# Will this change to a Trainium2 kernel pass its check?

The kernel runs 3 model parts in a row (nomic, lumina, bloom560) on the 8 cores of one Trainium2 chip. It is written with Tile and Bass and kept as a source tree under src/, which a build step joins into one file. The check builds it, runs it in the instruction-level simulator with the race detector on, and compares the outputs with a reference. The source before the change passes.

## The change

~~~diff
--- a/src/lumina/ffn.py
+++ b/src/lumina/ffn.py
@@ -43,12 +43,13 @@
         k.free[bank] = act.do([done], nc.scalar.copy, part[:, :, o : o + 2, :].rearrange("p r o j -> p o r j"), src)
         next(side, None)
     k.t[f"l_hid_free{q % 2}"] = done
-def rows(k, q, by_pe=False):
+def rows(k, q, pe_bank=None):
     nc, pe, act, dve = k.nc, k.pe, k.act, k.dve
-    parts, yT, x = k.at(f"l_sum{q}"), k.at("l_yT"), k.at("l_res")[:, :, 32 * q : 32 * q + 32]
-    if by_pe:
-        total = k.bank(3)[:, 0:384]
-        pe.wait(k.free[3])
+    parts, yT, x = k.at(f"l_sum{q}"), k.at(f"l_yT{q % 2}"), k.at("l_res")[:, :, 32 * q : 32 * q + 32]
+    bank = pe_bank or 3
+    if pe_bank:
+        total = k.bank(bank)[:, 0:384]
+        pe.wait(k.free[bank])
         for r in range(8):
             inst = nc.tensor.matmul(total, k.ident, parts[:, r, :], start=r == 0, stop=r == 7)
         done = pe.tick(inst)
@@ -62,16 +63,17 @@
             done = dve.do([dve.now], nc.vector.tensor_tensor, s[:, n, :], s[:, n, :], s[:, m, :], ADD)
             yield
     gate = mod(k, 5).unsqueeze(2).to_broadcast([128, KB, 32])
-    k.free[3] = done = dve.do([done, k.free[3]], nc.vector.tensor_tensor, k.at("l_y")[:], total.rearrange("p (b j) -> p b j", b=KB), gate, MUL)
+    k.free[bank] = done = dve.do([done, k.free[bank], k.t.get("l_y")], nc.vector.tensor_tensor, k.at("l_y")[:], total.rearrange("p (b j) -> p b j", b=KB), gate, MUL)
     yield
-    ready = dve.do([done], nc.vector.tensor_tensor, yT[:], k.at("l_y")[:], x, ADD)
+    ready = k.t["l_y"] = dve.do([done, k.t.get(f"l_yT{q % 2}")], nc.vector.tensor_tensor, yT[:], k.at("l_y")[:], x, ADD)
     yield
     for half in range(2):
         yield
-        ps = k.bank(3, BF)[0:32, 0:768]
-        pe.wait(ready, k.free[3])
+        ps = k.bank(bank, BF)[0:32, 0:768]
+        pe.wait(ready, k.free[bank])
         for i in range(6):
             inst = nc.tensor.transpose(ps[:, 128 * i : 128 * i + 128], yT[:, 6 * half + i, :], k.ident)
         lane, copy = (act, nc.scalar.copy) if half else (dve, nc.vector.tensor_copy)
-        ready = k.free[3] = lane.do([pe.tick(inst)], copy, k.at(f"l_rows{q}")[:, 768 * half : 768 * half + 768], ps)
+        k.t[f"l_yT{q % 2}"] = pe.tick(inst)
+        ready = k.free[bank] = lane.do([k.t[f"l_yT{q % 2}"]], copy, k.at(f"l_rows{q}")[:, 768 * half : 768 * half + 768], ps)
 
--- a/src/lumina/plan.py
+++ b/src/lumina/plan.py
@@ -25,7 +25,7 @@
     over = {**pack(tail["l_tanh0"].at, ("l_mT", (128, KB, OWN), BF), ("l_sq", (128, KB, OWN), BF)), **pack(tail["l_h0"].at, ("l_xb", (128, KB, OWN), BF))}
     assert tail["l_hid1"].end <= attn["b_keys"].at and tail["l_res"].end <= at
     down = pack(attn["b_keys"].at, *((f"l_part{i}", (128, 8, KB, 32), BF) for i in range(2)))
-    last = pack(tail["l_c"].at, ("l_y", (128, KB, 32), F32), ("l_yT", (128, KB, 32), BF))
+    last = pack(tail["l_c"].at, ("l_y", (128, KB, 32), F32), ("l_yT0", (128, KB, 32), BF), ("l_yT1", (128, KB, 32), BF))
     sums = pack(tail["l_hid1"].end, ("l_s", (128, 4, KB * 32), F32))
     return {**front, **attn, **tail, **over, **down, **last, **sums}
 def loads_mod(ins):
--- a/src/schedule.py
+++ b/src/schedule.py
@@ -105,7 +105,7 @@
     ex.send("sum2", flat(k.at("l_part0")))
     ex.send_to_first({"y1_0": k.at("l_rows0")[:]})
     with section(k, "lumina_ffn3"):
-        side = both(l_ffn.rows(k, 1), after(12, l_ffn.rows(k, 2)), after(9, b_ffn.steps(k)))
+        side = both(l_ffn.rows(k, 1), after(9, b_ffn.steps(k)))
         l_ffn.hidden(k, 3, side)
         l_ffn.down(k, 3, side)
     ex.send("sum3", flat(k.at("l_part1")))
@@ -113,11 +113,11 @@
         for _ in side:
             pass
     ex.send("b_parts", k.at("b_part")[:])
-    ex.send_to_first({f"y1_{q}": k.at(f"l_rows{q}")[:] for q in (1, 2)}, lambda: [store_y1(k, ex, q) for q in range(3)])
+    ex.send_to_first({"y1_1": k.at("l_rows1")[:]}, lambda: [store_y1(k, ex, q) for q in range(2)])
     with section(k, "lumina_rows3"):
-        for _ in l_ffn.rows(k, 3, by_pe=True):
+        for _ in both(l_ffn.rows(k, 2, 2), l_ffn.rows(k, 3, 3)):
             pass
-    ex.send_to_first({"y1_3": k.at("l_rows3")[:]}, lambda: store_y1(k, ex, 3))
+    ex.send_to_first({f"y1_{q}": k.at(f"l_rows{q}")[:] for q in (2, 3)}, lambda: [store_y1(k, ex, q) for q in (2, 3)])
     with section(k, "bloom_final"):
         final.run(k)
     k.nc.scalar.dma_start(k.outs[2][:, :], k.at("b_y2")[:])
~~~

## Review

The change moves rows for chunk 2 of lumina beside rows for chunk 3, splits l_yT into two tiles and moves y1_2 from the send of y1_1 to that of y1_3. This read of src/lumina/ffn.py is to show how rows, hidden and down use banks, tiles and waits before the change.

~~~text
$ cat -n src/lumina/ffn.py | sed -n '1,80p'
1	from src.common.names import ADD, BF, MUL, TANH
2	from src.lumina.config import FB, KB
3	from src.lumina.mod import mod
4	def take(k):
5	    units = {n: [k.stream.take(f"l_{n}", *([None] if n == "down" else [])) for _ in range(3)] for n in ("gate", "up", "down")}
6	    k.t["l_units"] = units
7	    k.t["l_gate"], k.t["l_up"] = (lambda b, f, n=n: units[n][b // 4][:, b % 4, f * 128 : f * 128 + 128] for n in ("gate", "up"))
8	    k.t["l_down"] = lambda b, o: units["down"][o // 4][:, b, o % 4 * 128 : o % 4 * 128 + 128]
9	def hidden(k, q, side):
10	    nc, pe, act, dve = k.nc, k.pe, k.act, k.dve
11	    x, hid = k.at(f"l_h2_{q}")[:].rearrange("p r (b j) -> p b r j", b=KB), k.at(f"l_hid{q % 2}")
12	    act_free = k.t.get(f"l_hid_free{q % 2}")
13	    for f in range(FB):
14	        i = f % 2
15	        banks, done = (4 + i, 6 + i), []
16	        tanh, silu = k.at(f"l_tanh{i}"), k.at(f"l_silu{i}")
17	        for bank, w in zip(banks, (k.t["l_gate"], k.t["l_up"])):
18	            ps = k.bank(bank)[:, 0:256]
19	            pe.wait(k.free[bank])
20	            for b in range(KB):
21	                inst = nc.tensor.matmul(ps, w(b, f), x[:, b], start=b == 0, stop=b == KB - 1)
22	            done.append(pe.tick(inst))
23	            if bank == banks[0]:
24	                t = act.do([done[0], k.t.get(f"l_tanh{i}")], nc.scalar.activation, tanh[:], ps, TANH, scale=0.5)
25	                s = k.free[bank] = k.t[f"l_tanh{i}"] = dve.do([t], nc.vector.scalar_tensor_tensor, silu[:], tanh[:], 1.0, ps, ADD, MUL)
26	            next(side, None)
27	        if (q, f) == (3, FB - 1):
28	            for unit in k.t["l_units"]["gate"] + k.t["l_units"]["up"]:
29	                k.stream.release(unit, done[1])
30	        k.free[banks[1]] = k.t["l_hid"] = dve.do([s, done[1], act_free], nc.vector.scalar_tensor_tensor, hid[:, f, :], silu[:], 0.5, ps, MUL, MUL)
31	def down(k, q, side):
32	    nc, pe, act = k.nc, k.pe, k.act
33	    part, hid = k.at(f"l_part{q % 2}"), k.at(f"l_hid{q % 2}")
34	    pe.wait(k.t["l_hid"], *(unit.ready for unit in k.t["l_units"]["down"]))
35	    for o in range(0, KB, 2):
36	        bank = 4 + o // 2 % 4
37	        pe.wait(k.free[bank])
38	        for i in range(2):
39	            for b in range(FB):
40	                inst = nc.tensor.matmul(k.bank(bank)[:, 256 * i : 256 * i + 256], k.t["l_down"](b, o + i), hid[:, b, :], start=b == 0, stop=b == FB - 1)
41	        done = pe.tick(inst)
42	        src = k.bank(bank).rearrange("p (o r j) -> p o r j", o=2, r=8)
43	        k.free[bank] = act.do([done], nc.scalar.copy, part[:, :, o : o + 2, :].rearrange("p r o j -> p o r j"), src)
44	        next(side, None)
45	    k.t[f"l_hid_free{q % 2}"] = done
46	def rows(k, q, by_pe=False):
47	    nc, pe, act, dve = k.nc, k.pe, k.act, k.dve
48	    parts, yT, x = k.at(f"l_sum{q}"), k.at("l_yT"), k.at("l_res")[:, :, 32 * q : 32 * q + 32]
49	    if by_pe:
50	        total = k.bank(3)[:, 0:384]
51	        pe.wait(k.free[3])
52	        for r in range(8):
53	            inst = nc.tensor.matmul(total, k.ident, parts[:, r, :], start=r == 0, stop=r == 7)
54	        done = pe.tick(inst)
55	    else:
56	        s = k.at("l_s")
57	        total = s[:, 0, :]
58	        for n in range(4):
59	            dve.do([], nc.vector.tensor_tensor, s[:, n, :], parts[:, n, :], parts[:, n + 4, :], ADD)
60	            yield
61	        for n, m in ((0, 2), (1, 3), (0, 1)):
62	            done = dve.do([dve.now], nc.vector.tensor_tensor, s[:, n, :], s[:, n, :], s[:, m, :], ADD)
63	            yield
64	    gate = mod(k, 5).unsqueeze(2).to_broadcast([128, KB, 32])
65	    k.free[3] = done = dve.do([done, k.free[3]], nc.vector.tensor_tensor, k.at("l_y")[:], total.rearrange("p (b j) -> p b j", b=KB), gate, MUL)
66	    yield
67	    ready = dve.do([done], nc.vector.tensor_tensor, yT[:], k.at("l_y")[:], x, ADD)
68	    yield
69	    for half in range(2):
70	        yield
71	        ps = k.bank(3, BF)[0:32, 0:768]
72	        pe.wait(ready, k.free[3])
73	        for i in range(6):
74	            inst = nc.tensor.transpose(ps[:, 128 * i : 128 * i + 128], yT[:, 6 * half + i, :], k.ident)
75	        lane, copy = (act, nc.scalar.copy) if half else (dve, nc.vector.tensor_copy)
76	        ready = k.free[3] = lane.do([pe.tick(inst)], copy, k.at(f"l_rows{q}")[:, 768 * half : 768 * half + 768], ps)
~~~

The lines show rows using bank 3 and shared tiles l_y, l_yT and l_res, with hidden and down on banks 4 to 7. This read of src/schedule.py is to show which sections run before the changed sections, and what after does.

~~~text
$ cat -n src/schedule.py | sed -n '1,80p'
1	from src.bloom import attend as b_attend
2	from src.bloom import cache, final, first, setup
3	from src.bloom import ffn as b_ffn
4	from src.common import consts, heads
5	from src.common.arena import SLAB
6	from src.common.core import Core
7	from src.common.exchange import Exchange
8	from src.common.names import BF
9	from src.common.plan import loads, whole
10	from src.common.section import section
11	from src.common.warm import warm
12	from src.lumina import attend as l_attend
13	from src.lumina import ffn as l_ffn
14	from src.lumina import fold, mod, z
15	from src.lumina import inputs as l_inputs
16	from src.lumina import oproj as l_oproj
17	from src.lumina import qkv as l_qkv
18	from src.nomic import attend, ffn, inputs, oproj, output, qkv
19	def nomic(k, ex):
20	    with section(k, "nomic_qkv"):
21	        inputs.load_weights(k)
22	        inputs.load(k)
23	        k.nc.scalar.preload_act_table_set(k.EXP_LN)
24	        consts.fill(k)
25	        consts.load(k)
26	        heads.fill(k)
27	        k.stream.feed()
28	        warm(k, 7, 14)
29	        qkv.run(k)
30	        consts.table(k, 4)
31	        mod.silu(k)
32	        k.nc.scalar.preload_act_table_set(k.EXP_LN)
33	        fold.fill(k)
34	    with section(k, "nomic_attention"):
35	        attend.run(k)
36	    ex.send("n_mix", k.at("n_send")[:])
37	    with section(k, "modulation"):
38	        mod.product(k, 5)
39	    ex.send("mod", k.at("l_own")[:])
40	    with section(k, "nomic_tail"):
41	        heads.clear_max(k)
42	        warm(k, 7, 8)
43	        oproj.run(k)
44	        ffn.run(k)
45	        k.nc.scalar.preload_act_table_set(k.EXP_LN)
46	        z.run(k)
47	    ex.send("z", k.at("l_z")[:].rearrange("p b c -> p (b c)"))
48	    with section(k, "nomic_rows"):
49	        l_inputs.load(k)
50	        fold.bias(k, 6)
51	        l_inputs.tables(k)
52	        output.run(k)
53	        warm(k, 7, 22)
54	    store_own_y0(k)
55	def lumina(k, ex):
56	    with section(k, "lumina_qkv"):
57	        l_qkv.run(k)
58	    ex.send_to_first({"y0": k.at("n_y0")[:].rearrange("p h c -> p (h c)")}, lambda: store_y0(k, ex))
59	    ex.next_group()
60	    with section(k, "lumina_attention"):
61	        setup.load(k)
62	        setup.constants(k)
63	        cache.load(k)
64	        l_attend.run(k)
65	    ex.send("l_mix", k.at("l_mix")[:])
66	    with section(k, "lumina_oproj"):
67	        setup.run(k, 1)
68	        l_oproj.run(k)
69	    for q in range(4):
70	        with section(k, f"lumina_h{q}"):
71	            l_oproj.quarter(k, q)
72	        ex.send(f"h2_{q}", k.at(f"l_h{q}")[:].rearrange("p b j -> p (b j)"))
73	    ex.send("x16", k.at("b_x16")[:].rearrange("p b t -> p (b t)"))
74	    with section(k, "bloom_keys"):
75	        cache.keys(k, range(8, 16), 2, act_only=True)
76	        warm(k, 4, 8)
77	def after(n, side):
78	    for _ in range(n):
79	        yield
80	    yield from side
~~~

The change to src/lumina/plan.py adds a second l_yT tile to the pack that begins at l_c's start. This read is to show the offsets and neighbours around l_c and the last pack: which tiles lie after l_yT0 and whether l_yT1 reaches into another live tile.

~~~text
$ cat -n src/lumina/plan.py | sed -n '1,60p'
1	from src.common.arena import end, pack
2	from src.common.names import BF, F32
3	from src.common.stream import matrix
4	from src.lumina.config import KB, KT, OWN
5	def persist(at):
6	    return pack(
7	        at, ("l_cond", (128, 2, 12), F32), ("l_c12", (128, 12), BF), ("l_own", (128, 9), F32), ("l_mod", (128, 8, 9), F32), ("l_scale", (128, 2, 12), F32),
8	        ("l_shift", (128, 12), BF), ("l_xT", (128, 6, OWN), BF), ("l_ln", (128, OWN), F32), ("l_r", (128, OWN), F32),
9	    )
10	def folded(at):
11	    return pack(at, ("l_w", (128, 6, 576), BF), ("l_wt", (128, 576), F32), ("l_bias", (128, 576), BF), ("l_ones", (128, 128), BF))
12	def work(heads, at):
13	    front = pack(
14	        at, ("l_c6", (128, 6, OWN), F32), ("l_sq6", (128, 6, OWN), BF), ("l_z", (128, 6, OWN), BF),
15	        ("l_cos", (128, KT, 32), BF), ("l_sin", (128, KT, 32), BF), ("l_gain", (128, 2, 64), BF), ("l_tabs", (128, 2, 2, KT, 64), BF),
16	        *((f"l_{n}{i}", s, t) for i in range(2) for n, s, t in (
17	            ("raw", (128, 6, 64), BF), ("ra", (128, 6, 64), BF), ("rb", (128, 6, 64), BF), ("rot", (128, 6, 64), BF),
18	            ("sqh", (128, 6, 64), BF), ("ss", (128, 6), F32), ("lnh", (128, 6), F32), ("rs", (128, 6), F32))),
19	    )
20	    attn = pack(at, ("l_pT0", (128, KT, 512), BF), ("l_pT1", (128, KT, 512), BF), ("b_keys", (128, 16, 2, 4, 64), BF))
21	    tail = pack(
22	        heads, ("l_res", (128, KB, OWN), F32), *((f"l_h{q}", (128, KB, 32), BF) for q in range(4)), ("l_c", (128, KB, OWN), F32),
23	        *((f"l_{n}{i}", (128, 256), F32) for i in range(2) for n in ("tanh", "silu")), *((f"l_hid{i}", (128, 4, 256), BF) for i in range(2)),
24	    )
25	    over = {**pack(tail["l_tanh0"].at, ("l_mT", (128, KB, OWN), BF), ("l_sq", (128, KB, OWN), BF)), **pack(tail["l_h0"].at, ("l_xb", (128, KB, OWN), BF))}
26	    assert tail["l_hid1"].end <= attn["b_keys"].at and tail["l_res"].end <= at
27	    down = pack(attn["b_keys"].at, *((f"l_part{i}", (128, 8, KB, 32), BF) for i in range(2)))
28	    last = pack(tail["l_c"].at, ("l_y", (128, KB, 32), F32), ("l_yT", (128, KB, 32), BF))
29	    sums = pack(tail["l_hid1"].end, ("l_s", (128, 4, KB * 32), F32))
30	    return {**front, **attn, **tail, **over, **down, **last, **sums}
31	def loads_mod(ins):
32	    w = ins["lumina_w_mod"]
33	    return [("l_wmod", (128, 4, 384), [(0, w[u * 512 : u * 512 + 512, c * 384 : c * 384 + 384])]) for c in range(3) for u in range(3)]
34	def loads(ins):
35	    qkv = []
36	    for u in range(4):
37	        rows = slice(u * 384, u * 384 + 384)
38	        qkv.append(("l_qkv", (128, 3, 576), [(192 * i, ins[f"lumina_w_{n}"][rows, :]) for i, n in enumerate("kqv")]))
39	    ffn = [unit for n in ("gate", "up", "down") for unit in matrix(f"l_{n}", ins[f"lumina_w_{n}"], 4, 512)]
40	    return qkv, matrix("l_o", ins["lumina_w_o"], 4, 512), ffn
~~~

The lines of src/lumina/plan.py pack l_y and one l_yT from l_c's start, and the diff packs l_yT1 behind l_yT0. This read of the rest of src/schedule.py is to show what both does and which sections surround lumina_ffn3.

~~~text
$ cat -n src/schedule.py | sed -n '77,156p'
77	def after(n, side):
78	    for _ in range(n):
79	        yield
80	    yield from side
81	def both(*sides):
82	    while [side for side in sides if next(side, side) is not side]:
83	        yield
84	def lumina_ffn_and_bloom(k, ex):
85	    with section(k, "lumina_ffn0"):
86	        l_ffn.take(k)
87	        side = first.steps(k)
88	        l_ffn.hidden(k, 0, side)
89	        l_ffn.down(k, 0, side)
90	    ex.send("b_part0", k.at("b_part0")[:].rearrange("p b t -> p (b t)"))
91	    ex.send("sum0", flat(k.at("l_part0")))
92	    side = after(8, b_attend.steps(k))
93	    with section(k, "lumina_ffn1"):
94	        l_ffn.hidden(k, 1, side)
95	        l_ffn.down(k, 1, side)
96	    ex.send("sum1", flat(k.at("l_part1")))
97	    ex.next_group()
98	    with section(k, "lumina_ffn2"):
99	        rows = l_ffn.rows(k, 0)
100	        l_ffn.hidden(k, 2, both(side, rows))
101	        l_ffn.down(k, 2, both(side, rows))
102	        for _ in both(side, rows):
103	            pass
104	    ex.send("b_mix", k.at("b_mix")[:])
105	    ex.send("sum2", flat(k.at("l_part0")))
106	    ex.send_to_first({"y1_0": k.at("l_rows0")[:]})
107	    with section(k, "lumina_ffn3"):
108	        side = both(l_ffn.rows(k, 1), after(12, l_ffn.rows(k, 2)), after(9, b_ffn.steps(k)))
109	        l_ffn.hidden(k, 3, side)
110	        l_ffn.down(k, 3, side)
111	    ex.send("sum3", flat(k.at("l_part1")))
112	    with section(k, "bloom_parts"):
113	        for _ in side:
114	            pass
115	    ex.send("b_parts", k.at("b_part")[:])
116	    ex.send_to_first({f"y1_{q}": k.at(f"l_rows{q}")[:] for q in (1, 2)}, lambda: [store_y1(k, ex, q) for q in range(3)])
117	    with section(k, "lumina_rows3"):
118	        for _ in l_ffn.rows(k, 3, by_pe=True):
119	            pass
120	    ex.send_to_first({"y1_3": k.at("l_rows3")[:]}, lambda: store_y1(k, ex, 3))
121	    with section(k, "bloom_final"):
122	        final.run(k)
123	    k.nc.scalar.dma_start(k.outs[2][:, :], k.at("b_y2")[:])
124	    for q in range(4):
125	        k.nc.scalar.dma_start(quarter(k, q)[0], k.at(f"l_rows{q}")[:])
126	def flat(part):
127	    return part[:].rearrange("p r b j -> p r (b j)")
128	def quarter(k, q):
129	    return k.outs[1][:, :].rearrange("(h r j) c -> h r j c", h=2, r=8)[q // 2, :, q % 2 * 32 : q % 2 * 32 + 32, :]
130	def store_y1(k, ex, q):
131	    k.nc.sync.dma_start(quarter(k, q)[1:], ex.outs[f"y1_{q}"].rearrange("(r j) c -> r j c", r=8)[1:])
132	def store_own_y0(k):
133	    out, y0 = k.outs[0], k.at("n_y0")
134	    for h in range(2):
135	        k.nc.scalar.dma_start(out[256 + 512 * h : 320 + 512 * h, :], y0[0:64, h, :])
136	        k.nc.scalar.dma_start(out[128 * h : 128 * h + 16, :], y0[64:80, h, :])
137	def store_y0(k, ex):
138	    rows, out = ex.outs["y0"].rearrange("(r j) (h c) -> r j h c", r=8, h=2), k.outs[0]
139	    for h in range(2):
140	        k.nc.sync.dma_start(out[320 + 512 * h : 768 + 512 * h, :].rearrange("(r j) c -> r j c", r=7), rows[1:, 0:64, h, :])
141	        k.nc.sync.dma_start(out[128 * h + 16 : 128 * h + 128, :].rearrange("(r j) c -> r j c", r=7), rows[1:, 64:80, h, :])
142	def run(tc, ins, outs):
143	    nc = tc.nc
144	    base = (nc.sbuf_base + 31) // 32 * 32
145	    dram = {name: nc.dram_tensor(name, [n, 1536], BF) for name, n in (("y0_rows", 640), *((f"y1_rows{q}", 256) for q in range(4)))}
146	    with nc.sbuf_tensor("slab", [128, SLAB // 2], BF), tc.manual_schedule():
147	        k = Core(tc, ins, outs, base, whole())
148	        k.stream.add(*loads(ins))
149	        ex = Exchange(k, dram)
150	        ex.next_group()
151	        nomic(k, ex)
152	        lumina(k, ex)
153	        lumina_ffn_and_bloom(k, ex)
154	        ex.close()
~~~

Hazards so far: l_y overwritten between rows 2 and rows 3, bank 2 shared, and l_yT1 overlapping another tile. In rows 2 and rows 3 under both, each writes l_y and yields before its l_yT add, so l_y may be overwritten. This read of src/common/core.py asks which class gives an engine its do, wait and tick.

~~~text
$ cat -n src/common/core.py | sed -n '1,80p'
1	from src.common import consts
2	from src.common.arena import Arena
3	from src.common.lanes import Lane
4	from src.common.plan import KEPT, SLOTS
5	from src.common.stream import Stream
6	class Core:
7	    EXP_LN = "natural_log_exp_and_others"
8	    def __init__(self, tc, ins, outs, base, plan):
9	        nc = tc.nc
10	        self.tc, self.nc, self.ins, self.outs = tc, nc, ins, outs
11	        self.mark = tc.alloc_semaphore("mark")
12	        self.pe, self.act, self.dve, self.pool, self.sp = (
13	            Lane(tc, e, n) for e, n in ((nc.tensor, "pe"), (nc.scalar, "act"), (nc.vector, "dve"), (nc.gpsimd, "pool"), (nc.sync, "sp"))
14	        )
15	        self.arena = Arena(nc, base, plan)
16	        self.at, self.bank, self.free = self.arena.at, self.arena.bank, self.arena.bank_free
17	        self.stream = Stream(self, SLOTS, KEPT)
18	        self.t = {}
19	    @property
20	    def ident(self):
21	        return self.at("ident")[:]
22	    @property
23	    def ones(self):
24	        return self.at("ones")[:]
25	    @property
26	    def eps(self):
27	        return {e: self.at("eps")[:, i : i + 1] for i, e in enumerate((1e-5, 1e-6))}
28	    def vec(self, name):
29	        return consts.vec(self, name)
~~~

The diff moves rows 2 onto bank 2. This read of src/bloom/ffn.py asks whether b_ffn uses bank 2 or 3 in lumina_ffn3.

~~~text
$ cat -n src/bloom/ffn.py | sed -n '1,60p'
1	from src.bloom.config import KB
2	from src.bloom.norm import norm
3	from src.common.linear import Weights, project
4	from src.common.names import ADD, BF, MUL, TANH
5	def product(k, name, units, bank, rhs, nk, nb, ready):
6	    ps = k.bank(bank)[:, 0 : nb * 16].rearrange("p (b t) -> p b t", b=nb)
7	    k.pe.wait(k.free[bank], *ready)
8	    per = nb // units
9	    for u in range(units):
10	        w = Weights(k, name, 1, nk, per * 128)
11	        w.take()
12	        for i in range(per):
13	            inst = project(k, ps[:, u * per + i, :], w, i * 128, rhs, nk)
14	            if nk * (i + 1) == 16 and i + 1 < per:
15	                yield
16	        done = k.pe.tick(inst)
17	        w.release(done)
18	        if u + 1 < units:
19	            yield
20	    k.t[name] = ps, done
21	def oproj(k):
22	    nc, dve = k.nc, k.dve
23	    yield from product(k, "b_o", 4, 0, lambda i: k.at("b_every")[:, i, :], 8, KB, [])
24	    (y, done), x1 = k.t["b_o"], k.at("b_x1")
25	    k.free[0] = done = dve.do([done], nc.vector.tensor_tensor, x1[:], y, k.at("b_x")[:], ADD)
26	    done = dve.do([done], nc.vector.tensor_tensor, x1[:], x1[:], k.vec("bloom560_b_o").unsqueeze(2).to_broadcast([128, KB, 16]), ADD)
27	    cast = k.act.do([done], nc.scalar.copy, k.at("b_xb")[:], x1[:])
28	    yield
29	    yield
30	    yield from norm(k, x1, k.at("b_xb"), cast, "g_m", "b_m")
31	def hidden(k):
32	    nc, dve, act = k.nc, k.dve, k.act
33	    yield from product(k, "b_up", 2, 1, lambda i: k.at("b_hT")[:, i, :], 8, 4, [k.t["b_hT"]])
34	    u, done = k.t["b_up"]
35	    pre, cube, t = (k.at(n)[:] for n in ("b_pre", "b_cube", "b_tanh"))
36	    k.free[1] = done = dve.do([done], nc.vector.tensor_tensor, pre, u, k.vec("bloom560_b_up").unsqueeze(2).to_broadcast([128, 4, 16]), ADD)
37	    done = dve.do([done], nc.vector.tensor_tensor, cube, pre, pre, MUL)
38	    done = dve.do([done], nc.vector.tensor_scalar, cube, cube, 0.044715, 1.0, MUL, ADD)
39	    done = dve.do([done], nc.vector.tensor_tensor, cube, cube, pre, MUL)
40	    done = act.do([done], nc.scalar.activation, t, cube, TANH, scale=0.7978845608028654)
41	    done = dve.do([done], nc.vector.scalar_tensor_tensor, t, t, 1.0, pre, ADD, MUL)
42	    k.t["b_hid"] = dve.do([done], nc.vector.tensor_scalar, k.at("b_hid")[:], t, 0.5, None, MUL)
43	    yield
44	    yield
45	def down(k):
46	    yield from product(k, "b_down", 2, 0, lambda i: k.at("b_hid")[:, i, :], 4, KB, [k.t["b_hid"]])
47	    y, done = k.t["b_down"]
48	    k.free[0] = k.dve.do([done], k.nc.vector.tensor_copy, k.at("b_part")[:].rearrange("p (b t) -> p b t", b=KB), y)
49	def steps(k):
50	    yield from oproj(k)
51	    yield from hidden(k)
52	    yield from down(k)
~~~

b_ffn names banks 0 and 1 in those lines and a norm whose banks are not shown. This read of src/common/lanes.py asks whether do on one engine skips waits, and how tickets order same-engine accesses to l_y.

~~~text
$ cat -n src/common/lanes.py | sed -n '1,60p'
1	class Lane:
2	    def __init__(self, tc, engine, name):
3	        self.engine, self.name = engine, name
4	        self.sem, self.count, self.seen = tc.alloc_semaphore(name), 0, {}
5	    def tick(self, inst):
6	        inst.then_inc(self.sem, 1)
7	        self.count += 1
8	        return self, self.count
9	    def wait(self, *tickets):
10	        for ticket in tickets:
11	            source, count = ticket or (self, 0)
12	            if self.seen.get(source.name, 0) < count:
13	                self.engine.wait_ge(source.sem, count)
14	                self.seen[source.name] = count
15	    def do(self, tickets, call, *args, **kw):
16	        self.wait(*tickets)
17	        return self.tick(call(*args, **kw))
18	    @property
19	    def now(self):
20	        return self, self.count
21	class Load:
22	    def __init__(self, tc, name):
23	        self.sem, self.name, self.count = tc.alloc_semaphore(name), name, 0
24	    def tick(self, inst):
25	        inst.then_inc(self.sem, 16)
26	        self.count += 16
27	        return self, self.count
~~~

The offsets of l_c and l_yT1 need OWN and KB of lumina. This read of src/lumina/config.py asks for both values.

~~~text
$ cat -n src/lumina/config.py | sed -n '1,20p'
1	ALL8 = ("core_a", "core_b", "hbm")
2	SHARDS = {
3	    "lumina_w_mod": (None, ALL8),
4	    "lumina_b_mod": (ALL8,),
5	    "lumina_w_q": (None, ALL8),
6	    "lumina_w_k": (None, ALL8),
7	    "lumina_w_v": (None, ALL8),
8	    "lumina_w_gate": (None, ALL8),
9	    "lumina_w_up": (None, ALL8),
10	    "lumina_w_down": (ALL8,),
11	}
12	T, D, FF = 1024, 1536, 4096
13	KB = D // 128
14	FB = 4
15	HEADS = 3
16	QT = KT = 8
17	OWN = 128
18	EPS = 1e-6
~~~

The bloom norm is named in src/bloom/ffn.py line 30. This read of src/bloom/norm.py asks which banks it takes during lumina_ffn3 and bloom_parts, since rows 2 takes bank 2 behind the ticket in k.free[2].

~~~text
$ cat -n src/bloom/norm.py | sed -n '1,50p'
1	from src.bloom.config import EPS, KB
2	from src.common.names import ADD, MUL
3	from src.common.norm import Norm
4	def norm(k, x, xb, ready, gain, bias):
5	    nc, dve = k.nc, k.dve
6	    spread = lambda ap: ap.unsqueeze(2).to_broadcast([128, KB, 16])
7	    n = Norm(k, x, k.at("b_c"), k.at("b_sq"), k.at("b_ln")[:], k.at("b_r")[:], KB, 16, KB, EPS, (1, 2))
8	    for b in range(KB):
9	        n.add(b, xb[:, b, :], ready)
10	    n.deviations(ready)
11	    yield
12	    yield
13	    n.squares_of(0)
14	    t, hT = k.at("b_t"), k.at("b_hT")
15	    done = dve.do([n.centered[0]], nc.vector.tensor_tensor, t[:], n.c[:], spread(k.vec("bloom560_" + gain)), MUL)
16	    k.nc.scalar.preload_act_table_set(k.EXP_LN)
17	    r = n.rstd()
18	    done = dve.do([done, r], nc.vector.tensor_tensor, t[:], t[:], n.r.unsqueeze(1).to_broadcast([128, KB, 16]), MUL)
19	    k.t["b_hT"] = dve.do([done], nc.vector.tensor_tensor, hT[:], t[:], spread(k.vec("bloom560_" + bias)), ADD)
20	    for _ in range(3):
21	        yield
~~~

b_ffn's norm takes banks 1 and 2 (src/bloom/norm.py line 7). This read of src/common/norm.py asks which ticket it leaves in k.free for bank 2, on which rows 2 waits.

~~~text
$ cat -n src/common/norm.py | sed -n '1,50p'
1	from src.common.names import ADD, EXP, LN, MUL, SQUARE
2	class Norm:
3	    def __init__(self, k, x, c, sq, ln, r, nb, width, group, eps, banks):
4	        self.k, self.x, self.c, self.sq, self.ln, self.r = k, x, c, sq, ln, r
5	        self.nb, self.width, self.group, self.eps = nb, width, group, eps
6	        self.banks = banks
7	        self.sum, self.var = (k.bank(b)[:, 0:width] for b in banks)
8	    def add(self, b, xb, ticket):
9	        k = self.k
10	        k.pe.wait(ticket, k.free[self.banks[0]] if b == 0 else None)
11	        inst = k.nc.tensor.matmul(self.sum, k.ones, xb, start=b == 0, stop=b == self.nb - 1)
12	        self.summed = k.pe.tick(inst)
13	    def deviations(self, ready):
14	        k, n, g = self.k, self.nb * 128, self.group
15	        k.dve.wait(ready, self.summed)
16	        self.centered, self.squared = {}, {}
17	        for b in range(0, self.nb, g):
18	            mean = self.sum.unsqueeze(1).to_broadcast([128, g, self.width])
19	            self.centered[b] = k.dve.tick(k.nc.vector.scalar_tensor_tensor(self.c[:, b : b + g, :], mean, -1.0 / n, self.x[:, b : b + g, :], MUL, ADD))
20	            self.squared[b] = k.act.do([self.centered[b]], k.nc.scalar.activation, self.sq[:, b : b + g, :], self.c[:, b : b + g, :], SQUARE)
21	        k.free[self.banks[0]] = self.centered[b]
22	    def squares_of(self, b):
23	        k = self.k
24	        k.pe.wait(self.squared[b], k.free[self.banks[1]] if b == 0 else None)
25	        for i in range(b, b + self.group):
26	            inst = k.nc.tensor.matmul(self.var, k.ones, self.sq[:, i, :], start=i == 0, stop=i == self.nb - 1)
27	        self.squares = k.pe.tick(inst)
28	    def center(self, ready):
29	        self.deviations(ready)
30	        for b in range(0, self.nb, self.group):
31	            self.squares_of(b)
32	    def rstd(self):
33	        k = self.k
34	        k.act.wait(self.squares)
35	        done = k.act.tick(k.nc.scalar.activation(self.ln, self.var, LN, scale=1.0 / (self.nb * 128), bias=k.eps[self.eps]))
36	        k.free[self.banks[1]] = done
37	        k.act.wait(done)
38	        return k.act.tick(k.nc.scalar.activation(self.r, self.ln, EXP, scale=-0.5))
~~~

src/common/norm.py line 36 leaves a ticket behind the Ln reader of bank 2, which closes that hazard. Does the detector report the l_y read of rows 2 as a data race?

## Verdict

1. The change runs rows 2 (bank 2) and rows 3 (bank 3) under both in lumina_rows3. It doubles l_yT but keeps one l_y.
2. Before, rows 2 stood 12 steps behind rows 1, whose seven yields (ffn.py 58-63) precede its use of l_y, and rows 3 ran alone.
3. Now the PE path has no yield before the gate multiply. By both (schedule.py 81-83) the Vector order is: rows 2 writes l_y; rows 3 writes l_y; rows 2 reads l_y into l_yT0; rows 3 reads l_y.
4. The new guard k.t["l_y"] is set at the add. When rows 3 issues its multiply, the entry still holds the ticket of rows 1, so it does not order rows 3 behind the read of rows 2.
5. The add of rows 2 waits on its own multiply and the l_yT0 ticket. Lane.wait (lanes.py 9-14) emits no wait for the multiply of rows 3, one count later. The read follows an unwaited Vector write to the same bytes: likely a data race; without the report, chunk 2 would get the values of chunk 3.
6. Bank 2: norm.py 35-36 stores the ticket after its last reader, and rows 2 waits on it. The bank 2 hazard is closed.
7. Memory: l_y 1536 + l_yT0 768 + l_yT1 768 = 3072 bytes, inside l_c's 12*128*4 = 6144. The overlap hazard is closed against tail neighbours.

Forecast: data race.

## The check

~~~text
tile_stack_nomic_lumina_bloom560.py: 45 modules, 1607 lines
E   concourse.bass_interp.WorkerRaceCondition: Worker process crashed during simulation: 1 (exit code 1), 2 (exit code 1), 3 (exit code 1), 4 (exit code 1), 5 (exit code 1), 6 (exit code 1), 7 (exit code 1), 8 (exit code 1)
E   Worker 1 raised bass_rust.RaceCondition: Single-core race (core 0)
E   WRITE(timed_kernel/l_y_5445) without proper synchronization with prior op WRITE(timed_kernel/l_y_5445) which is DVE instruction #464, but this WRITE is only synchronized with DVE instructions through #463.
E   Prior Instruction I-6657 : DVE TensorTensor wait:S[mark]>=18 out=[dt.float32@timed_kernel/l_y_5445_set:[[384, 128], [1, 384]]] in=[dt.float32@banks2_set:[[1024, 128], [1, 384]], dt.float32@timed_kernel/l_mod_96_set+60:[[72, 128], [1, 12], [0, 32]]] op=AluOpType.mult  update:S[dve]++1 layer=timed_kernel
E   Current Instruction I-6667 : DVE TensorTensor wait:S[pe]>=523 out=[dt.float32@timed_kernel/l_y_5445_set:[[384, 128], [1, 384]]] in=[dt.float32@banks2_set+512:[[1024, 128], [1, 384]], dt.float32@timed_kernel/l_mod_96_set+60:[[72, 128], [1, 12], [0, 32]]] op=AluOpType.mult  update:S[dve]++1 layer=timed_kernel
E   Prior WRITE AP: PhysicalAccessPattern(ap=[[384, 128], [1, 384]], offset=0, dtype=dt.float32, dynamic_ap_info=None, memref='timed_kernel/l_y_5445', memsetref='timed_kernel/l_y_5445_set', shape_register=None, bass_ap=None)
E   Current WRITE AP: PhysicalAccessPattern(ap=[[384, 128], [1, 384]], offset=0, dtype=dt.float32, dynamic_ap_info=None, memref='timed_kernel/l_y_5445', memsetref='timed_kernel/l_y_5445_set', shape_register=None, bass_ap=None)
E   Shadow view of prior WRITE:1979
E   Shadow view of current WRITE:1979
E   Prior Instruction Traceback:
E     File "test_sim_stack_nomic_lumina_bloom560.py", line 1161, in test_tile_stack_nomic_lumina_bloom560
E       _rtest()
E     File "test_sim_stack_nomic_lumina_bloom560.py", line 867, in test_tile_stack_nomic_lumina_bloom560
E       _ret = tile_stack_nomic_lumina_bloom560_kernel(tc, ins, outs)
E     File "src/main.py:8, in tile_stack_nomic_lumina_bloom560_kernel
E       schedule__run(tc, ins, outs)
E     File "src/schedule.py:153, in schedule__run
E       schedule__lumina_ffn_and_bloom(k, ex)
E     File "src/schedule.py:118, in schedule__lumina_ffn_and_bloom
E       for _ in schedule__both(lumina_ffn__rows(k, 2, 2), lumina_ffn__rows(k, 3, 3)):
E     File "src/schedule.py:82, in schedule__both
E       while [side for side in sides if next(side, side) is not side]:
E     File "src/lumina/ffn.py:66, in lumina_ffn__rows
E       k.free[bank] = done = dve.do([done, k.free[bank], k.t.get("l_y")], nc.vector.tensor_tensor, k.at("l_y")[:], total.rearrange("p (b j) -> p b j", b=lumina_config__KB), gate, common_names__MUL)
E     File "src/common/lanes.py:17, in do
E       return self.tick(call(*args, **kw))
E   Current Instruction Traceback:
E     File "test_sim_stack_nomic_lumina_bloom560.py", line 1161, in test_tile_stack_nomic_lumina_bloom560
E       _rtest()
E     File "test_sim_stack_nomic_lumina_bloom560.py", line 867, in test_tile_stack_nomic_lumina_bloom560
E       _ret = tile_stack_nomic_lumina_bloom560_kernel(tc, ins, outs)
E     File "src/main.py:8, in tile_stack_nomic_lumina_bloom560_kernel
E       schedule__run(tc, ins, outs)
E     File "src/schedule.py:153, in schedule__run
E       schedule__lumina_ffn_and_bloom(k, ex)
E     File "src/schedule.py:118, in schedule__lumina_ffn_and_bloom
E       for _ in schedule__both(lumina_ffn__rows(k, 2, 2), lumina_ffn__rows(k, 3, 3)):
E     File "src/schedule.py:82, in schedule__both
E       while [side for side in sides if next(side, side) is not side]:
E     File "src/lumina/ffn.py:66, in lumina_ffn__rows
...
E     File "src/common/lanes.py:17, in do
E       return self.tick(call(*args, **kw))
E   caused by RuntimeError: in instruction I-6667: OpDebugInfo(OpDebugInfoData { op_name: None, tensorizer_id: None, filename: Some("tile_stack_nomic_lumina_bloom560.py"), lineno: Some(63), bass_funcname: Some("common_lanes__Lane.do"), kernel_name: Some("test_tile_stack_nomic_lumina_bloom560:timed_kernel"), 
E   (The other workers' errors are in this exception's `raised`, and on stderr.)
1 failed
~~~

## Finding the cause

The run answered that it is a data race on l_y, reported already at the write of rows 3 after the write of rows 2, before the read that was weighed. A pair of l_y tiles would separate the two chunks. Does the changed kernel pass once l_y is doubled and guarded by parity?

The message names WRITE of l_y after WRITE of l_y, Vector instruction I-6667 after I-6657 (#464), with order known through #463 alone. Both come from the gate multiply at src/lumina/ffn.py line 66: I-6657 reads bank 2, so it is rows 2, and I-6667 reads banks2 at +512, so it is rows 3. both (src/schedule.py 81-83) steps rows 2 to its first yield and then rows 3 to its own. The key k.t["l_y"] is set at the later add, so rows 3 still finds the ticket of rows 1 and gets no wait for the multiply of rows 2. The line of the change that sets it off is src/schedule.py line 118, both over rows 2 and rows 3, while the plan kept a single l_y.

~~~diff
--- a/src/lumina/ffn.py
+++ b/src/lumina/ffn.py
@@ -63,9 +63,10 @@
             done = dve.do([dve.now], nc.vector.tensor_tensor, s[:, n, :], s[:, n, :], s[:, m, :], ADD)
             yield
     gate = mod(k, 5).unsqueeze(2).to_broadcast([128, KB, 32])
-    k.free[bank] = done = dve.do([done, k.free[bank], k.t.get("l_y")], nc.vector.tensor_tensor, k.at("l_y")[:], total.rearrange("p (b j) -> p b j", b=KB), gate, MUL)
+    y = f"l_y{q % 2}"
+    k.free[bank] = done = dve.do([done, k.free[bank], k.t.get(y)], nc.vector.tensor_tensor, k.at(y)[:], total.rearrange("p (b j) -> p b j", b=KB), gate, MUL)
     yield
-    ready = k.t["l_y"] = dve.do([done, k.t.get(f"l_yT{q % 2}")], nc.vector.tensor_tensor, yT[:], k.at("l_y")[:], x, ADD)
+    ready = k.t[y] = dve.do([done, k.t.get(f"l_yT{q % 2}")], nc.vector.tensor_tensor, yT[:], k.at(y)[:], x, ADD)
     yield
     for half in range(2):
         yield
--- a/src/lumina/plan.py
+++ b/src/lumina/plan.py
@@ -25,7 +25,7 @@
     over = {**pack(tail["l_tanh0"].at, ("l_mT", (128, KB, OWN), BF), ("l_sq", (128, KB, OWN), BF)), **pack(tail["l_h0"].at, ("l_xb", (128, KB, OWN), BF))}
     assert tail["l_hid1"].end <= attn["b_keys"].at and tail["l_res"].end <= at
     down = pack(attn["b_keys"].at, *((f"l_part{i}", (128, 8, KB, 32), BF) for i in range(2)))
-    last = pack(tail["l_c"].at, ("l_y", (128, KB, 32), F32), ("l_yT0", (128, KB, 32), BF), ("l_yT1", (128, KB, 32), BF))
+    last = pack(tail["l_c"].at, *((f"l_{n}{i}", (128, KB, 32), t) for n, t in (("y", F32), ("yT", BF)) for i in range(2)))
     sums = pack(tail["l_hid1"].end, ("l_s", (128, 4, KB * 32), F32))
     return {**front, **attn, **tail, **over, **down, **last, **sums}
 def loads_mod(ins):
~~~

The kernel should pass: rows 2 writes l_y0 and rows 3 writes l_y1, each behind the ticket of the earlier chunk of its parity. The four tiles take 2*1536 + 2*768 = 4608 bytes of the 6144 of l_c. An unseen fault in the merged sends is less likely.

~~~text
tile_stack_nomic_lumina_bloom560.py: 45 modules, 1608 lines
Relative error of output 0 in the simulator: 3.199e-03
Relative error of output 1 in the simulator: 3.839e-03
Relative error of output 2 in the simulator: 5.302e-03
1 passed
~~~

The fix was run again with one part left out at a time (lines of the changed kernel):
- src/lumina/ffn.py:66: needed; without it: E   KeyError: 'l_y'
- src/lumina/ffn.py:68: needed; without it: E   KeyError: 'l_y'
- src/lumina/plan.py:28: needed; without it: E   KeyError: 'l_y0'

## Why

In lumina_rows3, `both` (src/schedule.py line 118) steps rows 2 and rows 3 alternately while they share the tile l_y. In src/lumina/ffn.py, rows yields after its gate multiply and stores k.t["l_y"] at the later add. Rows 3 looks up that ticket before rows 2 has stored its own, so its multiply gets no wait for that of rows 2. The first run reports a RaceCondition: the WRITE of l_y by I-6667 is synchronized with DVE instructions through #463, while the prior WRITE, I-6657, is #464. With l_y0 and l_y1 by parity, the kernel passes; the left-out runs stop at a KeyError and isolate nothing.

In these versions, an l_y tile shared by two chunks failed where the second's multiply came between the first's multiply and add, and held where it was ordered behind that add.

Read before the verdict: src/lumina/ffn.py:1-80, src/schedule.py:1-80, src/lumina/plan.py:1-60, src/schedule.py:77-156, src/common/core.py:1-80, src/bloom/ffn.py:1-60, src/common/lanes.py:1-60, src/lumina/config.py:1-20, src/bloom/norm.py:1-50, src/common/norm.py:1-50.
